# Will this change to a Trainium2 kernel pass its check?

The kernel runs 3 model parts in a row (fnetl, yuan, dsdec) on the 8 cores of one Trainium2 chip. It is written with Tile and Bass and kept as a source tree under src/, which a build step joins into one file. The check builds it, runs it in the instruction-level simulator with the race detector on, and compares the outputs with a reference. The source before the change passes.

## The change

~~~diff
--- a/src/dsdec/loads.py
+++ b/src/dsdec/loads.py
@@ -15,11 +15,9 @@
     return Load(place, kit.arena[place], kit.arena[place][:], kit.ins[name][:, :, :].rearrange("(k p) h e -> p k (h e)", k=KC))
 def first(kit):
     a, ins, out = kit.arena, kit.ins, []
-    for b in (2, 0, 1):
-        out += sequence(kit, b)
-    out += angles(kit) + [latent(kit, "WUK", "dsdec_w_uk"), latent(kit, "WUV", "dsdec_w_uv")]
-    out += layout.load(kit, "WQ3", "dsdec_w_q") + layout.load(kit, "WKV", "dsdec_w_kv")
-    return out + [Load("GCR", a["GCR"], a["GCR"][:, :], ins["dsdec_g_c"][:].unsqueeze(0).to_broadcast([3, 512]))]
+    out += sequence(kit, 2) + sequence(kit, 0) + angles(kit) + [latent(kit, "WUK", "dsdec_w_uk")]
+    out += layout.load(kit, "WQ3", "dsdec_w_q") + layout.load(kit, "WKV", "dsdec_w_kv") + sequence(kit, 1)
+    return out + [latent(kit, "WUV", "dsdec_w_uv"), Load("GCR", a["GCR"], a["GCR"][:, :], ins["dsdec_g_c"][:].unsqueeze(0).to_broadcast([3, 512]))]
 def rest(kit):
     a, ins = kit.arena, kit.ins
     out = layout.paired(layout.load(kit, "WG3", "dsdec_w_gate", 4), layout.load(kit, "WU3", "dsdec_w_up", 4))
--- a/src/fnetl/loads.py
+++ b/src/fnetl/loads.py
@@ -13,6 +13,6 @@
         for place, name in (("CD", "fnetl_cos_d"), ("SD", "fnetl_sin_d")):
             rows = ins[name][:, :].rearrange("(k p) f -> p k f", k=KP)
             out.append(Load(f"{place}{k}", a[place], a[place][:, k : k + 2, :], rows[:, k : k + 2, :]))
-    out += [constants.load_of(kit, "TABF", constants.tables())] + layout.load(kit, "WU1", "fnetl_w_m0up", 2)
+    out += layout.load(kit, "WU1", "fnetl_w_m0up", 2) + [constants.load_of(kit, "TABF", constants.tables())]
     return out + layout.load(kit, "WD1", "fnetl_w_m0down", 2)
 
--- a/src/fnetl/stage_ffn.py
+++ b/src/fnetl/stage_ffn.py
@@ -7,8 +7,7 @@
 GELU, ALU = mybir.ActivationFunctionType.Gelu_apprx_tanh, mybir.AluOpType
 ALL = 8 * HALF
 BIAS_BANK = 7
-EVEN_BANKS, AHEAD = (5, 6, 7, 0, 1, 2, 3, 4), 4
-FIRST_FOLDS = 4
+EVEN_BANKS, AHEAD = (5, 6, 7, 0, 1, 2, 3, 4), 6
 def residual(kit):
     nc, a, dve, pool = kit.nc, kit.arena, kit.dve, kit.pool
     both = a["STAT"][:, 0:KD]
@@ -83,25 +82,26 @@
 def even_up(kit):
     nc, a, pe, act, dve = kit.nc, kit.arena, kit.pe, kit.act, kit.dve
     with kit.section("fnetl_even_up") as s:
-        folds = FoldHalves(kit, ("WK", range(KD)), ("WQ", range(FIRST_FOLDS)))
-        up(kit, EVEN, (4, 5, 6, 7), lambda m: folds.steps(3))
-        kit.stream.feed(until="WV", after=(pe, 3))
+        folds = FoldHalves(kit, ("WK", range(KD)))
+        up(kit, EVEN, (4, 5, 6, 7), lambda m: folds.steps(2))
+        kit.stream.feed(until="WQ", after=(pe, 3))
         nc.scalar.preload_act_table_set(norm.TABLES)
         s.ends_all(pe, act)
         s.last()
         s.ends(pe, *a.get("IN1", "WU1"))
-        s.ends(act, *a.get("H1", "STAT", "WK", "WQ", "FOLD", "YGA"))
-        s.ends(dve, *a.get("YGA", "WK", "WQ", "FOLD"))
-def even_down_ahead(kit):
-    for m in range(0, AHEAD, 2):
+        s.ends(act, *a.get("H1", "STAT", "WK", "FOLD", "YGA"))
+        s.ends(dve, *a.get("YGA", "WK", "FOLD"))
+def even_down_ahead(kit, first, last):
+    for m in range(first, last, 2):
         pair = (m, m + 1)
-        down_products(kit, EVEN, pair, [kit.arena.bank(EVEN_BANKS[n], ALL) for n in pair])
+        kit.pe.tick(down_products(kit, EVEN, pair, [kit.arena.bank(EVEN_BANKS[n], ALL) for n in pair])[-1])
 def even_down(kit):
     a, pe, act, dve = kit.arena, kit.pe, kit.act, kit.dve
     with kit.section("fnetl_even_down") as s:
-        folds = FoldHalves(kit, ("WQ", range(FIRST_FOLDS, KD)))
-        down(kit, s, EVEN, EVEN_BANKS, made=AHEAD, meanwhile=lambda m: folds.steps(1))
-        kit.stream.feed(until="UP1:0", after=(pe, 2))
+        folds = FoldHalves(kit, ("WQ", range(KD)))
+        folds.steps(2)
+        down(kit, s, EVEN, EVEN_BANKS, made=AHEAD, meanwhile=lambda m: folds.steps(2))
+        kit.stream.feed(until="UP0:1", after=(pe, 1))
         s.ends_all(pe, act, dve)
         s.last()
         s.ends(pe, *a.get("H1", "WD1"))
--- a/src/fnetl/stage_norm.py
+++ b/src/fnetl/stage_norm.py
@@ -14,10 +14,10 @@
     with kit.section("fnetl_norm") as s:
         full = summed(kit, s, ODD, "SUM0", (0, 1))
         banks, sums = [[a.bank(bank, 4 * HALF)] for bank in (0, 1)], [a.bank(bank, HALF) for bank in (2, 3)]
-        count, rate = norm.centered(kit, full, banks, sums, vec(kit, "fnetl_g_b0"), tokens=HALF, meanwhile=lambda: stage_ffn.even_down_ahead(kit))
+        count, rate = norm.centered(kit, full, banks, sums, vec(kit, "fnetl_g_b0"), tokens=HALF, meanwhile=lambda: stage_ffn.even_down_ahead(kit, 0, 4))
         act.hold(nc.vector, count)
         dve.chain()
-        enter.run(kit, s, a["CV"][:, :, :HALF], rate, a.bank(4, HALF))
+        enter.run(kit, s, a["CV"][:, :, :HALF], rate, a.bank(4, HALF), lambda: stage_ffn.even_down_ahead(kit, 4, stage_ffn.AHEAD))
         s.last()
         s.ends(pe, *a.get("CB", "IDF", "X1R", "VB", "SQ", "SQ2", "ONES_B", "H1", "WD1"))
         s.ends(act, *a.get("VB", "VS", "CV", "SQ", "LNR", "Y0T", "EPS", "SQ2"))
--- a/src/fnetl/stage_rows.py
+++ b/src/fnetl/stage_rows.py
@@ -8,7 +8,7 @@
 def partial(kit):
     nc, a = kit.nc, kit.arena
     with kit.section("fnetl_dft") as s:
-        kit.stream.feed(until="TABF")
+        kit.stream.feed(until="WU1:0")
         rank = nc.scalar.partition_id()
         rows = kit.ins["fnetl_x"][bass.ds(rank // 2 * (2 * ROWS), 2 * ROWS), :].rearrange("(w p) f -> p w f", w=2)
         kit.stream.aside(nc.scalar, [constants.own_masks(kit, rank * 128), Load("XH", a["XH"], a["XH"][:], rows)], 0)
@@ -24,7 +24,7 @@
 def run(kit):
     nc, a, pe, act, dve, pool = kit.nc, kit.arena, kit.pe, kit.act, kit.dve, kit.pool
     with kit.section("fnetl_rows") as s:
-        kit.stream.feed(until="WU1:1", after=(pool, pool.tick(nc.gpsimd.nop())))
+        kit.stream.feed(until="TABF", after=(pool, pool.tick(nc.gpsimd.nop())))
         banks, full = dft.whole_sums(kit, s, lambda: constants.turn_vectors(kit, 5))
         count, rate = norm.centered(kit, full, banks, [a.bank(4, 80), a.bank(7, 80)], vec(kit, "fnetl_g_a0"), tokens=ROWS)
         act.hold(nc.vector, count)
--- a/src/yuan/enter.py
+++ b/src/yuan/enter.py
@@ -9,7 +9,7 @@
     dve.tick(nc.vector.tensor_tensor(cv, cv, norm.over(rate, KZ), MULT))
     dve.chain()
     return [dve.tick(nc.vector.tensor_tensor(out, cv, norm.along(vec(kit, "fnetl_b_b0"), ROWS), ADD)) for out in outs]
-def run(kit, s, cv, rate, total):
+def run(kit, s, cv, rate, total, meanwhile):
     nc, a, pe, act, dve = kit.nc, kit.arena, kit.pe, kit.act, kit.dve
     squares, z = a["SQ2"][:, 0:KZ, :], part_of(a["Y0T"][:], ODD)
     sent, made = scaled(kit, cv, rate, a["ZR"][:], z)
@@ -17,6 +17,7 @@
     dve.hold(nc.scalar, made)
     act.hold(nc.tensor, act.tick(nc.scalar.activation(squares, z, ACTF.Square)))
     pe.hold(nc.scalar, pe.tick(norm.column_sum(kit, total, squares)))
+    meanwhile()
     norm.inverse_rms(kit, total, ROWS, 1024, place=a["LNZ"])
     s.ends(act, a["LNZ"])
 
--- a/src/yuan/loads.py
+++ b/src/yuan/loads.py
@@ -8,7 +8,7 @@
         for c, name in enumerate(("yuan_cos", "yuan_sin"))
     ]
 def plan(kit):
-    out = layout.load(kit, "WK", "yuan_w_k") + layout.load(kit, "WQ", "yuan_w_q") + angles(kit)
+    out = layout.load(kit, "WK", "yuan_w_k") + angles(kit) + layout.load(kit, "WQ", "yuan_w_q")
     return out + layout.load(kit, "WV", "yuan_w_v") + gate_up(kit, 0)[:2] + layout.load(kit, "WO", "yuan_w_o")
 def gate_up(kit, half):
     gate, up = (layout.load(kit, f"{place}{half}", name, 2, 8 * half) for place, name in (("GATE", "yuan_w_gate"), ("UP", "yuan_w_up")))
~~~

## Review

The diff reorders loads in three plans, moves feed limits, and splits even_down_ahead into two calls. This look starts from the hunk in src/fnetl/stage_ffn.py: how do down, down_products and up use banks, ticks and waits around EVEN_BANKS and AHEAD?

~~~text
$ cat -n src/fnetl/stage_ffn.py | sed -n '1,80p'
1	from concourse import mybir
2	from src.common import constants, evacuate, norm
3	from src.common.constants import vec
4	from src.common.layout import cols
5	from src.fnetl.config import EVEN, HALF, KD, KF, ODD, ROWS, part_of
6	from src.yuan.prepare import FoldHalves
7	GELU, ALU = mybir.ActivationFunctionType.Gelu_apprx_tanh, mybir.AluOpType
8	ALL = 8 * HALF
9	BIAS_BANK = 7
10	EVEN_BANKS, AHEAD = (5, 6, 7, 0, 1, 2, 3, 4), 4
11	FIRST_FOLDS = 4
12	def residual(kit):
13	    nc, a, dve, pool = kit.nc, kit.arena, kit.dve, kit.pool
14	    both = a["STAT"][:, 0:KD]
15	    dve.hold(nc.gpsimd, dve.tick(nc.vector.tensor_tensor(both, vec(kit, "fnetl_b_a0"), vec(kit, "fnetl_b_m0down"), ALU.add)))
16	    for part in (ODD, EVEN):
17	        x, rate = a["X1R"][:, part], part_of(a["LNR"][:, 80 : 80 + ROWS], part)
18	        pool.tick(nc.gpsimd.tensor_tensor(x, part_of(a["CV"][:], part), norm.over(rate, KD), ALU.mult))
19	        pool.chain()
20	        pool.tick(nc.gpsimd.tensor_tensor(x, x, norm.along(both, HALF), ALU.add))
21	def bias_of(kit):
22	    return kit.arena["STAT"][:, KD : KD + KF]
23	def hidden_bias(kit):
24	    nc, a, pe, dve = kit.nc, kit.arena, kit.pe, kit.dve
25	    column, sums = vec(kit, "fnetl_b_a0"), a.bank(BIAS_BANK, KF)
26	    for m in range(KF):
27	        for k in range(KD):
28	            ins = nc.tensor.matmul(sums[:, m : m + 1], a["WU1"][:, k, cols(m)], column[:, k : k + 1], start=k == 0, stop=k == KD - 1)
29	    pe.hold(nc.vector, pe.tick(ins))
30	    return dve.tick(nc.vector.tensor_tensor(bias_of(kit), sums, vec(kit, "fnetl_b_m0up"), ALU.add))
31	def up(kit, part, banks, meanwhile=None):
32	    nc, a, pe, act = kit.nc, kit.arena, kit.pe, kit.act
33	    got, out = a[f"IN{part}"][:].rearrange("p r (k t) -> p r k t", k=KD), a["H1"][:, :, ALL * part : ALL * part + ALL]
34	    filled = []
35	    for m in range(KF):
36	        for k in range(KD):
37	            ins = nc.tensor.matmul(a.bank(banks[m], ALL), a["WU1"][:, k, cols(m)], got[:, :, k, :], start=k == 0, stop=k == KD - 1)
38	            if m == k == 0:
39	                pe.tick(ins)
40	        full = pe.tick(ins)
41	        if meanwhile:
42	            meanwhile(m)
43	        pe.hold(nc.scalar, full)
44	        filled.append(act.tick(nc.scalar.activation(out[:, m, :], a.bank(banks[m], ALL), GELU, bias=bias_of(kit)[:, m : m + 1])))
45	    return filled
46	def down_products(kit, part, blocks, outs, filled=None):
47	    nc, a = kit.nc, kit.arena
48	    hidden = a["H1"][:, :, ALL * part : ALL * part + ALL]
49	    for i, ks in enumerate((range(KF // 2), range(KF // 2, KF))):
50	        done = []
51	        if filled and blocks[0] == 0:
52	            kit.stream.hold(nc.tensor, f"WD1:{i}")
53	        for m, out in zip(blocks, outs):
54	            for k in ks:
55	                if filled and m == 0:
56	                    kit.act.hold(nc.tensor, filled[k])
57	                ins = nc.tensor.matmul(out, a["WD1"][:, k, cols(m)], hidden[:, k, :], start=k == 0, stop=k == KF - 1)
58	            done.append(ins)
59	    return done
60	def down(kit, s, part, banks, filled=None, made=0, meanwhile=None):
61	    def product(blocks, outs):
62	        return down_products(kit, part, blocks, outs, filled)
63	    evacuate.by_receiver(kit, s, KD, banks, product, per_part=KD, tokens=HALF, part=part, made=made, after_pair=meanwhile)
64	def odd(kit):
65	    nc, a, pe, act, dve, pool = kit.nc, kit.arena, kit.pe, kit.act, kit.dve, kit.pool
66	    with kit.section("fnetl_ffn") as s:
67	        residual(kit)
68	        s.ends(pool, a["X1R"])
69	        bias_done = hidden_bias(kit)
70	        constants.cast_tables_rest(kit)
71	        s.ends(dve, *a.get("TABF", "CB"))
72	        nc.scalar.preload_act_table(GELU)
73	        kit.stream.feed(until="CSN", after=(pe, 2))
74	        dve.hold(nc.tensor, bias_done)
75	        filled = up(kit, ODD, (0, 1, 2, 3))
76	        down(kit, s, ODD, (4, 5, 6, 7, 0, 1, 2, 3), filled)
77	        s.ends_all(pe, act, dve)
78	        s.last()
79	        s.ends(pool, *a.get("CV", "STAT", "LNR"))
80	        s.ends(pe, *a.get("IN0", "H1", "WU1", "WD1", "VECB"))
~~~

Lines 1-80 gave the bank map: EVEN_BANKS still puts blocks 4 and 5 in banks 1 and 2, which with AHEAD at 6 are made ahead too, and down hands made to evacuate.by_receiver; lines after 80 are still missing. This look continues the same file: what did even_up, even_down_ahead and even_down wait on and feed before the change?

~~~text
$ cat -n src/fnetl/stage_ffn.py | sed -n '81,125p'
81	        s.ends(act, *a.get("H1", "STAT"))
82	        s.ends(dve, *a.get("STAT", "VECB"))
83	def even_up(kit):
84	    nc, a, pe, act, dve = kit.nc, kit.arena, kit.pe, kit.act, kit.dve
85	    with kit.section("fnetl_even_up") as s:
86	        folds = FoldHalves(kit, ("WK", range(KD)), ("WQ", range(FIRST_FOLDS)))
87	        up(kit, EVEN, (4, 5, 6, 7), lambda m: folds.steps(3))
88	        kit.stream.feed(until="WV", after=(pe, 3))
89	        nc.scalar.preload_act_table_set(norm.TABLES)
90	        s.ends_all(pe, act)
91	        s.last()
92	        s.ends(pe, *a.get("IN1", "WU1"))
93	        s.ends(act, *a.get("H1", "STAT", "WK", "WQ", "FOLD", "YGA"))
94	        s.ends(dve, *a.get("YGA", "WK", "WQ", "FOLD"))
95	def even_down_ahead(kit):
96	    for m in range(0, AHEAD, 2):
97	        pair = (m, m + 1)
98	        down_products(kit, EVEN, pair, [kit.arena.bank(EVEN_BANKS[n], ALL) for n in pair])
99	def even_down(kit):
100	    a, pe, act, dve = kit.arena, kit.pe, kit.act, kit.dve
101	    with kit.section("fnetl_even_down") as s:
102	        folds = FoldHalves(kit, ("WQ", range(FIRST_FOLDS, KD)))
103	        down(kit, s, EVEN, EVEN_BANKS, made=AHEAD, meanwhile=lambda m: folds.steps(1))
104	        kit.stream.feed(until="UP1:0", after=(pe, 2))
105	        s.ends_all(pe, act, dve)
106	        s.last()
107	        s.ends(pe, *a.get("H1", "WD1"))
108	        s.ends(act, *a.get("WQ", "FOLD", "YGA"))
109	        s.ends(dve, *a.get("YGA", "WQ", "FOLD"))
~~~

The diff moves the limits of kit.stream.feed in fnetl_dft, fnetl_rows, even_up and even_down, and stage_ffn.py line 73 also feeds until CSN after a count. This look follows kit.stream: what does feed do with until, after and a limit already passed or missing?

~~~text
$ cat -n src/common/stream.py | sed -n '1,80p'
1	from collections import namedtuple
2	RING = 7
3	Load = namedtuple("Load", "key target dst src")
4	Ticket = namedtuple("Ticket", "section sem value")
5	def kilobytes(load):
6	    return load.dst.free_nbytes() / 1024
7	class Stream:
8	    def __init__(self, tc):
9	        self.nc = tc.nc
10	        self.sems = [tc.alloc_semaphore(f"stream_{i}") for i in range(RING)]
11	        self.counts = [0] * RING
12	        self.turn = 0
13	        self.section = None
14	        self.group = []
15	        self.pending, self.tickets = [], {}
16	        self.sides = [tc.alloc_semaphore(f"stream_side{i}") for i in range(2)]
17	    def enter(self, section):
18	        self.section, self.counts = section, [0] * RING
19	    def plan(self, *lists):
20	        for loads in lists:
21	            self.pending += loads
22	    def feed(self, size=None, *, until=None, after=None):
23	        if after:
24	            after[0].hold(self.nc.sync, after[1])
25	        if until:
26	            size = sum(map(kilobytes, self.pending[: 1 + max(i for i, x in enumerate(self.pending) if x.key == until)]))
27	        while self.pending and size >= kilobytes(self.pending[0]) - 0.01:
28	            load = self.pending.pop(0)
29	            size -= kilobytes(load)
30	            self.start(load)
31	    def aside(self, engine, loads, lane):
32	        for load in loads:
33	            engine.dma_start(load.dst, load.src).then_inc(self.sides[lane], 16)
34	        for load in loads:
35	            self.section.at(self.sides[lane], 16 * len(loads), (load.target,))
36	            self.tickets[load.key] = [Ticket(self.section, self.sides[lane], 16 * len(loads))]
37	    def start(self, load):
38	        engine = self.nc.sync
39	        if self.group and self.group[-1].key != load.key:
40	            self.close()
41	        i = self.turn % RING
42	        if not self.group and self.counts[i]:
43	            engine.wait_ge(self.sems[i], self.counts[i])
44	        engine.dma_start(load.dst, load.src).then_inc(self.sems[i], 16)
45	        self.counts[i] += 16
46	        self.group.append(load)
47	    def close(self):
48	        if self.group:
49	            i = self.turn % RING
50	            self.section.at(self.sems[i], self.counts[i], {id(load.target): load.target for load in self.group}.values())
51	            self.tickets.setdefault(self.group[0].key, []).append(Ticket(self.section, self.sems[i], self.counts[i]))
52	            self.group = []
53	            self.turn += 1
54	    def hold(self, engine, *keys):
55	        self.close()
56	        for ticket in (t for key in keys for t in self.tickets[key]):
57	            if ticket.section is self.section:
58	                engine.wait_ge(ticket.sem, ticket.value)
~~~

The second read showed even_up reading WU1 and feeding until WV; stream.py lines 25-30 raise on a limit no longer pending and lines 54-58 skip tickets of an earlier section. This look follows every feed, hold and ticket of the stream: which keys are held where, and which limits are asked?

~~~text
$ grep -rnE 'stream\.|TABF' src
src/schedule.py:22:    kit.stream.plan(
src/schedule.py:29:    assert not kit.stream.pending, kit.stream.pending[0].key
src/common/section.py:10:        self.kit.stream.enter(self)
src/common/section.py:27:        self.kit.stream.close()
src/common/constants.py:41:    kit.stream.aside(engine, loads, 1)
src/common/constants.py:52:    kit.stream.hold(nc.vector, "MASKS")
src/common/constants.py:60:    kit.stream.hold(nc.tensor, "VECR")
src/common/constants.py:67:    kit.dve.tick(kit.nc.vector.tensor_copy(kit.arena["CB"][:, 128:WIDTH], kit.arena["TABF"][:]))
src/common/plan.py:50:    "TABF": ("C", 8768, (128, 316), f32),
src/fnetl/stage_rows.py:11:        kit.stream.feed(until="TABF")
src/fnetl/stage_rows.py:14:        kit.stream.aside(nc.scalar, [constants.own_masks(kit, rank * 128), Load("XH", a["XH"], a["XH"][:], rows)], 0)
src/fnetl/stage_rows.py:27:        kit.stream.feed(until="WU1:1", after=(pool, pool.tick(nc.gpsimd.nop())))
src/fnetl/stage_ffn.py:52:            kit.stream.hold(nc.tensor, f"WD1:{i}")
src/fnetl/stage_ffn.py:71:        s.ends(dve, *a.get("TABF", "CB"))
src/fnetl/stage_ffn.py:73:        kit.stream.feed(until="CSN", after=(pe, 2))
src/fnetl/stage_ffn.py:88:        kit.stream.feed(until="WV", after=(pe, 3))
src/fnetl/stage_ffn.py:104:        kit.stream.feed(until="UP1:0", after=(pe, 2))
src/fnetl/dft.py:12:    kit.stream.hold(nc.tensor, "CT")
src/fnetl/dft.py:27:    nc, a, pe, act, dve, hold = kit.nc, kit.arena, kit.pe, kit.act, kit.dve, kit.stream.hold
src/fnetl/loads.py:16:    out += [constants.load_of(kit, "TABF", constants.tables())] + layout.load(kit, "WU1", "fnetl_w_m0up", 2)
src/dsdec/stage_cache.py:22:            kit.stream.feed(**fed, after=(pe, pe.n))
src/dsdec/stage_attend.py:96:        kit.stream.feed(until="WD3", after=(kit.pool, kit.pool.tick(nc.gpsimd.nop())))
src/yuan/stage_ffn.py:39:        kit.stream.feed(until="GCR")
src/yuan/stage_ffn.py:42:        kit.stream.hold(nc.tensor, "GATE1:1", "UP1:1")
src/yuan/stage_ffn.py:62:        kit.stream.feed(until="WU3:0", after=(pe, full))
src/yuan/stage_ffn.py:83:        kit.stream.hold(nc.tensor, "WDN")
src/yuan/prepare.py:14:                kit.stream.hold(nc.scalar, place)
~~~

stream.py lines 19-21 build one pending list from plans, in the order the caller passes them. This look asks where plan is called and in which order the stages of fnetl, yuan and dsdec run.

~~~text
$ cat -n src/schedule.py | sed -n '1,80p'
1	from src.common.exchange import gather, scatter, scatter_rows, scatter_tokens, to_partner, to_root
2	from src.common.kit import Kit
3	from src.dsdec import config as dsdec_config
4	from src.dsdec import loads as dsdec_loads
5	from src.dsdec import stage_attend, stage_cache, stage_out, stage_queries
6	from src.dsdec import stage_ffn as dsdec_ffn
7	from src.dsdec import stage_finish as dsdec_finish
8	from src.fnetl import config as fnetl_config
9	from src.fnetl import loads as fnetl_loads
10	from src.fnetl import stage_ffn, stage_norm, stage_rows
11	from src.yuan import config as yuan_config
12	from src.yuan import loads as yuan_loads
13	from src.yuan import prepare, stage_attention, stage_finish
14	from src.yuan import stage_ffn as yuan_ffn
15	from src.yuan import stage_norm as yuan_norm
16	def spec():
17	    return {**fnetl_config.SPEC, **yuan_config.SPEC, **dsdec_config.SPEC}
18	def flat(t):
19	    return t[:].rearrange("p m t -> p (m t)")
20	def run(tc, ins, outs):
21	    kit = Kit(tc, ins, outs)
22	    kit.stream.plan(
23	        fnetl_loads.plan(kit), yuan_loads.plan(kit), yuan_loads.gate_up(kit, 0)[2:], yuan_loads.gate_up(kit, 1),
24	        yuan_loads.down(kit), dsdec_loads.first(kit), dsdec_loads.rest(kit),
25	    )
26	    fnetl(kit)
27	    yuan(kit)
28	    dsdec(kit)
29	    assert not kit.stream.pending, kit.stream.pending[0].key
30	def halves(kit, name):
31	    return (gather(flat(kit.arena[f"{name}{part}"]), kit.arena[f"IN{part}"][:]) for part in range(2))
32	def scatter_parts(kit):
33	    return (scatter(kit.arena[f"OUT{part}"][:], kit.arena[f"SUM{part}"][:]) for part in range(2))
34	def store(kit, engine, out, rows):
35	    for _ in kit.exchange.on_root([engine.engine]):
36	        engine.dma_start(out, rows)
37	def fnetl(kit):
38	    a, exchange = kit.arena, kit.exchange
39	    stage_rows.partial(kit)
40	    exchange.send(to_partner(lambda rank: a["PS"][:, 1 - rank % 2], a["PX"][:]))
41	    stage_rows.run(kit)
42	    exchange.send(*halves(kit, "X1B"))
43	    stage_ffn.odd(kit)
44	    with exchange.over(*a.get("SUM0", "GZ", "RATEZ", "SUME")):
45	        exchange.send(scatter(a["OUT0"][:], a["SUM0"][:]))
46	        stage_ffn.even_up(kit)
47	        prepare.turn_angles(kit, (2, 3))
48	        stage_norm.run(kit)
49	        exchange.send(gather(flat(a["ZR"]), a["GZ"][:]), gather(a["LNZ"][:, 40:80], a["RATEZ"][:]))
50	        stage_ffn.even_down(kit)
51	        exchange.send(scatter(a["OUT1"][:], a["SUME"][:]))
52	def yuan(kit):
53	    a, exchange, send = kit.arena, kit.exchange, kit.exchange.send
54	    with exchange.over(*a.get("SUM0", "SUM1", "IN0", "IN1", "RATE")):
55	        stage_attention.run(kit)
56	        send(*scatter_parts(kit))
57	        stage_norm.even(kit)
58	        yuan_norm.run(kit)
59	        exchange.start(*halves(kit, "H2T"), gather(a["LNR"][:, 80:120], a["RATE"][:]))
60	        stage_norm.even_scaled(kit)
61	        stage_norm.rows(kit, 3)
62	        exchange.arrive(1, block=True)
63	        yuan_ffn.first(kit)
64	        exchange.arrive()
65	    send(to_root(a["Y0R"][:80, :], a["Y0G"][:], lambda r: a["Y0G"][:, r, :]))
66	    store(kit, kit.nc.gpsimd, kit.outs[0][:, :].rearrange("(r p) f -> p r f", r=8), a["Y0G"][:])
67	    yuan_ffn.run(kit)
68	    last_rows = [gather(flat(a[f"P24{part}"]), a[f"GX{part}"][:]) for part in range(2)]
69	    rows = [scatter(a[f"OUT{part}"][:], a[f"IN{part}"][:]) for part in range(2)]
70	    send(*(x for pair in zip(last_rows, rows) for x in pair))
71	def dsdec(kit):
72	    nc, a, send = kit.nc, kit.arena, kit.exchange.send
73	    stage_cache.run(kit)
74	    stage_queries.first(kit)
75	    stage_queries.run(kit)
76	    send(scatter_tokens(a["QS"][:], a["GQ"][:]))
77	    stage_attend.run(kit)
78	    kit.tc.no_sync_barrier()
79	    send(*(scatter_rows(a["CTX"][32 * b : 32 * b + 16, :], a["GC"][8 * b : 8 * b + 8]) for b in range(3)))
80	    stage_out.run(kit)
~~~

The grep showed the feed limit GCR at src/yuan/stage_ffn.py:39 and a hold on GATE1:1 and UP1:1 at line 42; schedule.py:23-24 puts gate_up and down before dsdec first. This look opens that stage: which tiles end where?

~~~text
$ cat -n src/yuan/stage_ffn.py | sed -n '1,80p'
1	from concourse import mybir
2	from src.common import evacuate, norm
3	from src.common.layout import cols
4	from src.yuan.config import FT, KD, LATE, ROWS, T
5	SILU, MULT = mybir.ActivationFunctionType.Silu, mybir.AluOpType.mult
6	BANKS = ((0, 1), (2, 3), (4, 5), (6, 7))
7	SHORT = FT[-1][1]
8	def outputs(kit, m):
9	    count, up_from = FT[m][1], 64 if FT[m][1] <= 64 else 0
10	    gate, up = (kit.arena.bank(bank, T) for bank in BANKS[m % 4])
11	    return gate[:count, :], up[up_from : up_from + count, :]
12	def products(kit, m, *quarters):
13	    a, (first, count), per = kit.arena, FT[m], KD // 4
14	    for quarter in quarters:
15	        half, at = quarter // 2, per * (quarter % 2)
16	        got = a[f"IN{half}"][:].rearrange("p r (k t) -> p r k t", k=KD // 2)
17	        for k in range(at, at + per):
18	            for out, name in zip(outputs(kit, m), ("GATE", "UP")):
19	                ins = kit.nc.tensor.matmul(
20	                    out, a[f"{name}{half}"][:, k, first : first + count], got[:, :, k, :],
21	                    start=quarter == 0 and k == 0, stop=quarter == 3 and k == at + per - 1,
22	                )
23	    return ins
24	def first(kit):
25	    pe = kit.pe
26	    with kit.section("yuan_ffn_first") as s:
27	        kit.pool.hold(kit.nc.sync, kit.pool.tick(kit.nc.gpsimd.nop()))
28	        for m in range(4):
29	            ins = products(kit, m, 0, 1)
30	        pe.hold(kit.nc.gpsimd, pe.tick(ins))
31	        kit.pool.tick(kit.nc.gpsimd.nop())
32	        s.last()
33	        s.ends(pe, *kit.arena.get("IN0", "GATE0", "UP0"))
34	        s.ends_all(pe)
35	def run(kit):
36	    nc, a, pe, act, dve = kit.nc, kit.arena, kit.pe, kit.act, kit.dve
37	    with kit.section("yuan_ffn") as s:
38	        made = []
39	        kit.stream.feed(until="GCR")
40	        for m in range(4):
41	            products(kit, m, 2)
42	        kit.stream.hold(nc.tensor, "GATE1:1", "UP1:1")
43	        for m, (_, count) in enumerate(FT):
44	            if m >= 4:
45	                dve.hold(nc.tensor, made[m - 4])
46	                products(kit, m, 0, 1, 2)
47	            full = pe.tick(products(kit, m, 3))
48	            (gate, up), scaled, gated = outputs(kit, m), a["GT"][:count, m % 2], a["SG"][:count, m % 2, :]
49	            pe.hold(nc.vector, full)
50	            rate = a["RATE"][:count].rearrange("p r t -> p (r t)")
51	            over = dve.tick(nc.vector.tensor_tensor(scaled[:, 0, :], gate, rate, MULT))
52	            dve.tick(nc.vector.tensor_tensor(scaled[:, 1, :], up, rate, MULT))
53	            dve.hold(nc.scalar, over)
54	            act.hold(nc.vector, act.tick(nc.scalar.activation(gated, scaled[:, 0, :], SILU)))
55	            dve.chain()
56	            if m == len(FT) - 1:
57	                nc.vector.tensor_tensor(a["HID"][64 : 64 + count, m, :], gated, scaled[:, 1, :], MULT)
58	            made.append(dve.tick(nc.vector.tensor_tensor(a["HID"][:count, m, :], gated, scaled[:, 1, :], MULT)))
59	        s.ends(act, a["GT"])
60	        s.ends(dve, *a.get("GT", "RATE"))
61	        s.ends(pe, *a.get("IN0", "IN1", "GATE0", "UP0", "GATE1", "UP1"))
62	        kit.stream.feed(until="WU3:0", after=(pe, full))
63	        nc.scalar.preload_act_table_set(norm.TABLES)
64	        def product(blocks, outs):
65	            for m, out in zip(blocks, outs):
66	                for k in range(len(FT) - 1):
67	                    if m == 0:
68	                        dve.hold(nc.tensor, made[k])
69	                    nc.tensor.matmul(out, a["WDN"][:, k, cols(m)], a["HID"][:, k, :], start=k == 0, stop=False)
70	            if blocks[0] == 0:
71	                dve.hold(nc.tensor, made[-1])
72	            return [
73	                nc.tensor.matmul(out, a["WDN"][half, len(FT) - 1, cols(m)], a["HID"][half, len(FT) - 1, :], start=False, stop=True)
74	                for half, m, out in zip((slice(0, SHORT), slice(64, 64 + SHORT)), blocks, outs)
75	            ]
76	        def last_rows(part):
77	            act.hold(nc.vector)
78	            dve.chain()
79	            late = a[f"OUT{part}"][:, 7, :].rearrange("p (m t) -> p m t", m=8)[:, :, LATE:]
80	            dve.tick(nc.vector.tensor_tensor(a[f"P24{part}"][:], late, a["XM"][:, 8 * part : 8 * part + 8, :], mybir.AluOpType.add))
~~~

The grep showed TABF at src/common/plan.py:50 with a region, offset, shape and type. The reordered loads, WU1, TABF, WQ, the yuan angles and the dsdec ones, depend on who shares their bytes: what offsets does this table give?

~~~text
$ cat -n src/common/plan.py | sed -n '1,80p'
1	from concourse import mybir
2	bf, f32 = mybir.dt.bfloat16, mybir.dt.float32
3	REGIONS = {
4	    "K": 7552,
5	    "A": 44032,
6	    "B": 32768,
7	    "C": 24576,
8	    "D": 16384,
9	    "F": 27648,
10	    "H": 12288,
11	    "OUT": 10240,
12	    "IN": 10240,
13	    "W1": 2560,
14	    "W2": 6144,
15	    "W6": 4864,
16	    "W7": 1280,
17	    "W8": 1280,
18	    "W9": 1664,
19	    "W11": 4096,
20	    "W12": 768,
21	    "W13": 2304,
22	}
23	PLACES = {
24	    "CB": ("K", 0, (128, 444), bf),
25	    "ONES_B": ("K", 1280, (128, 128), bf),
26	    "IDF": ("K", 1536, (128, 128), f32),
27	    "VECB": ("K", 2048, (128, 108), bf),
28	    "YGA": ("K", 2272, (128, 16), f32),
29	    "EPS": ("K", 2336, (128, 1), f32),
30	    "TURN3": ("K", 2368, (128, 2), bf),
31	    "COS2": ("K", 2400, (128, 320), bf),
32	    "SIN2": ("K", 3040, (128, 320), bf),
33	    "M3": ("K", 3680, (128, 128), bf),
34	    "STAT": ("K", 4064, (128, 64), f32),
35	    "LNR": ("K", 4320, (128, 160), f32),
36	    "GCR": ("K", 4960, (3, 512), bf),
37	    "QP": ("K", 5984, (128, 5, 3, 32), bf),
38	    "IMW": ("K", 6944, (128, 2, 128), bf),
39	    "MASKS": ("K", 7488, (128, 3), f32),
40	    "X": ("A", 0, (128, 5, 512), bf),
41	    "CD": ("A", 5120, (128, 4, 1024), bf),
42	    "SD": ("A", 13312, (128, 4, 1024), bf),
43	    "CT": ("A", 21504, (80, 2, 2, 640), bf),
44	    "X1R": ("C", 0, (128, 2, 8, 40), f32),
45	    "CTT": ("A", 26624, (128, 5, 320), bf),
46	    "PT": ("A", 29824, (128, 4, 2, 160), bf),
47	    "XH": ("A", 32384, (80, 2, 512), bf),
48	    "PS": ("A", 34432, (128, 2, 8, 80), bf),
49	    "PX": ("W8", 0, (128, 8, 80), bf),
50	    "TABF": ("C", 8768, (128, 316), f32),
51	    "VECR": ("C", 10816, (128, 128), bf),
52	    "CSN": ("C", 11584, (80, 2, 4, 64), bf),
53	    "Y0R": ("W11", 2048, (128, 1024), bf),
54	    "H1": ("C", 12800, (128, 4, 640), bf),
55	    "WU1": ("D", 0, (128, 8, 512), bf),
56	    "WD1": ("D", 8192, (128, 4, 1024), bf),
57	    "FOLD": ("H", 0, (128, 4, 256), bf),
58	    "VS": ("W1", 0, (128, 8, 80), f32),
59	    "CV": ("W2", 0, (128, 8, 80), f32),
60	    "SQ": ("W2", 2560, (128, 8, 80), bf),
61	    "X1B0": ("W2", 3840, (128, 8, 40), bf),
62	    "X1B1": ("W2", 4480, (128, 8, 40), bf),
63	    "VB": ("W7", 0, (128, 8, 80), bf),
64	    "Y0T": ("W8", 0, (128, 8, 80), bf),
65	    "Y0G": ("D", 0, (80, 8, 1024), bf),
66	    "SUME": ("C", 17920, (128, 8, 320), bf),
67	    "CVE": ("C", 7680, (128, 8, 40), f32),
68	    "SQE": ("C", 8960, (128, 8, 40), bf),
69	    "VBE": ("C", 9600, (128, 8, 40), bf),
70	    "VSE": ("C", 10240, (128, 8, 40), f32),
71	    "SUM0": ("H", 2048, (128, 8, 320), bf),
72	    "SUM1": ("H", 7168, (128, 8, 320), bf),
73	    "OUT0": ("OUT", 0, (128, 8, 320), bf),
74	    "OUT1": ("OUT", 5120, (128, 8, 320), bf),
75	    "IN0": ("IN", 0, (128, 8, 320), bf),
76	    "IN1": ("IN", 5120, (128, 8, 320), bf),
77	    "GATE0": ("A", 0, (128, 8, 688), bf),
78	    "UP0": ("A", 11008, (128, 8, 688), bf),
79	    "GATE1": ("A", 22016, (128, 8, 688), bf),
80	    "UP1": ("A", 33024, (128, 8, 688), bf),
~~~

The grep showed prepare.py:14 holding a place for scalar, and the diff folds the whole of WQ in even_down and only WK in even_up. This look asks how FoldHalves steps and where it holds each load.

~~~text
$ cat -n src/yuan/prepare.py | sed -n '1,75p'
1	from concourse import mybir
2	from src.yuan.config import KZ
3	ALU = mybir.AluOpType
4	RING = 4
5	class FoldHalves:
6	    def __init__(self, kit, *pieces):
7	        self.kit, self.todo, self.added = kit, [(place, k) for place, blocks in pieces for k in blocks], []
8	    def steps(self, count):
9	        kit, nc = self.kit, self.kit.nc
10	        for _ in range(min(count, len(self.todo))):
11	            (place, k), n = self.todo.pop(0), len(self.added)
12	            w, high = kit.arena[place], kit.arena["FOLD"][:, n % RING, :]
13	            if k == 0 or n == 0:
14	                kit.stream.hold(nc.scalar, place)
15	            if n >= RING:
16	                kit.dve.hold(nc.scalar, self.added[n - RING])
17	            low, high_gain = (kit.arena["YGA"][:, at : at + 1] for at in (k, k + KZ))
18	            kit.act.hold(nc.vector, kit.act.tick(nc.scalar.mul(high, w[:, k + KZ, :], high_gain)))
19	            self.added.append(kit.dve.tick(nc.vector.scalar_tensor_tensor(w[:, k, :], w[:, k, :], low, high, ALU.mult, ALU.add)))
20	def turn_angles(kit, banks):
21	    nc, a, pe, dve = kit.nc, kit.arena, kit.pe, kit.dve
22	    with kit.section("yuan_angles") as s:
23	        turned = []
24	        for c, bank in enumerate(banks):
25	            out = a.bank(bank, 320)
26	            for i in range(4):
27	                for half in (slice(0, 64), slice(64, 128)):
28	                    ins = nc.tensor.matmul(out[half, 80 * i : 80 * i + 80], a["CSN"][:, c, i, :], a["CB"][:80, :80], start=True, stop=True)
29	            turned.append((out, pe.tick(ins)))
30	        for (out, count), place in zip(turned, a.get("COS2", "SIN2")):
31	            pe.hold(nc.vector, count)
32	            dve.tick(nc.vector.tensor_copy(place[:], out))
33	        s.last()
34	        s.ends(pe, *a.get("CSN", "CB"))
35	        s.ends(dve, *a.get("COS2", "SIN2"))
36	        s.ends_all(pe, dve)
~~~

The table gave regions: GATE0, UP0, GATE1 and UP1 take separate bytes of region A. In src/yuan/stage_ffn.py products reads quarter 2 at line 41 before the hold at line 42. Open hazard: GATE1:0 and UP1:0 may now load there unwaited. What order and keys does gate_up give?

~~~text
$ cat -n src/yuan/loads.py | sed -n '1,30p'
1	from src.common import layout
2	from src.common.stream import Load
3	from src.yuan.config import HID
4	def angles(kit):
5	    csn = kit.arena["CSN"]
6	    return [
7	        Load("CSN", csn, csn[:, c], kit.ins[name][:, :].rearrange("(i p) e -> p i e", i=4))
8	        for c, name in enumerate(("yuan_cos", "yuan_sin"))
9	    ]
10	def plan(kit):
11	    out = layout.load(kit, "WK", "yuan_w_k") + layout.load(kit, "WQ", "yuan_w_q") + angles(kit)
12	    return out + layout.load(kit, "WV", "yuan_w_v") + gate_up(kit, 0)[:2] + layout.load(kit, "WO", "yuan_w_o")
13	def gate_up(kit, half):
14	    gate, up = (layout.load(kit, f"{place}{half}", name, 2, 8 * half) for place, name in (("GATE", "yuan_w_gate"), ("UP", "yuan_w_up")))
15	    return layout.paired(gate, up)
16	def down(kit):
17	    wd, src = kit.arena["WDN"], kit.ins["yuan_w_down"]
18	    out = [Load("WDN", wd, wd[:, k, :], src[128 * k : 128 * k + 128, :]) for k in range(5)]
19	    return out + [Load("WDN", wd, wd[at : at + HID - 640, 5, :], src[640:HID, :]) for at in (0, 64)]
~~~

The FoldHalves lines showed a hold before block 0 of a place and before an object's first fold, and a four-slot FOLD ring guarded by added counts. stream.py passes semaphores, counts and targets to section.at, and the grep listed src/common/section.py lines 10 and 27. Does a section wait on a load by itself before a tile is read?

~~~text
$ cat -n src/common/section.py | sed -n '1,75p'
1	class Section:
2	    def __init__(self, kit, name):
3	        self.kit, self.done = kit, {}
4	        self.guard = kit.tc.tile_critical(name=name, done=self.done)
5	    def __enter__(self):
6	        for line in self.kit.lines:
7	            line.n = 0
8	        self.kit.arena.touched.clear()
9	        self.kit.arena.used.clear()
10	        self.kit.stream.enter(self)
11	        self.guard.__enter__()
12	        return self
13	    def ends(self, line, *tensors):
14	        self.at(line.sem, line.n, tensors)
15	    def ends_all(self, *lines):
16	        for line in lines:
17	            self.ends(line, *(self.kit.arena.banks[i] for i in sorted(self.kit.arena.touched)))
18	    def at(self, sem, value, tensors):
19	        self.done.setdefault((sem, value), []).extend(t[:] for t in tensors)
20	    def last(self):
21	        for line in self.kit.lines:
22	            if line.n:
23	                line.chain()
24	                line.tick(line.engine.nop())
25	                self.at(line.sem, line.n, ())
26	    def __exit__(self, *exc):
27	        self.kit.stream.close()
28	        listed = {t.name for tensors in self.done.values() for t in tensors}
29	        missing = {name for name in self.kit.arena.used if self.kit.arena.placed[name].name not in listed}
30	        assert exc[0] or not missing, f"done= leaves out {sorted(missing)}: the section would drain"
31	        for line in self.kit.lines:
32	            assert exc[0] or not line.n or (line.sem, line.n) in self.done, "last() is missing"
33	        return self.guard.__exit__(*exc)
~~~

Hazards named so far: GATE1:0 and UP1:0 unwaited at line 41 of the yuan feed-forward stage, banks 1 and 2 filled early, TABF arriving later, and reordered dsdec loads. This look asks how layout.load and paired form keys, which settles what falls behind the limit UP0:1.

~~~text
$ grep -rnE 'def (load|paired|cols|load_of)|Load\(|zip\(|return out|parts|per_part|made' src/common
src/common/evacuate.py:2:def by_receiver(kit, s, blocks, banks, product, *, per_part, tokens, part=0, made=0, after_pair=None, after_part=None):
src/common/evacuate.py:12:        full = [pe.tick(ins) for ins in product(pair, outs)] if first >= made else [0, 0]
src/common/evacuate.py:13:        for m, out, count in zip(pair, outs, full):
src/common/evacuate.py:18:            to = fold.part_view(kit, part + m // per_part, per_part)
src/common/evacuate.py:19:            left.append((line, line.tick(copy(to[:, :, m % per_part, :], out.rearrange("p (s t) -> p s t", s=8)))))
src/common/evacuate.py:22:        if first % per_part == per_part - 2:
src/common/evacuate.py:23:            whole = part + first // per_part
src/common/constants.py:31:    return Load("MASKS", kit.arena["MASKS"], kit.arena["MASKS"][:], table[bass.ds(row, 128), :])
src/common/constants.py:35:def load_of(kit, place, values):
src/common/constants.py:36:    return Load(place, kit.arena[place], kit.arena[place][:], kit.nc.inline_tensor(values, name=f"values_{place}")[:, :])
src/common/constants.py:40:        loads.append(Load("VECR", rows, rows[at : at + blocks, :], ins[name][:].rearrange("(r w) -> r w", w=128)))
src/common/layout.py:2:def cols(block):
src/common/layout.py:4:def load(kit, place, name, pieces=1, first=0):
src/common/layout.py:10:        Load(key, a, a[:, i : i + step, :], whole[:, first + i : first + i + step, :])
src/common/layout.py:11:        for key, i in zip(keys, range(0, blocks, step))
src/common/layout.py:13:def paired(first, second):
src/common/layout.py:14:    return [one for pair in zip(first, second) for one in pair]
src/common/exchange.py:39:    def send(self, *parts):
src/common/exchange.py:40:        direct = [part for part in parts if part.direct()]
src/common/exchange.py:42:            with self.over(*(part.dst for part in parts), rooted=len(direct) == len(parts)):
src/common/exchange.py:43:                return self.send(*parts)
src/common/exchange.py:44:        self.start(*(part for part in parts if not part.direct()))
src/common/exchange.py:49:    def start(self, *parts):
src/common/exchange.py:50:        for part in parts:
src/common/exchange.py:59:    def _point_to_point(self, parts):
src/common/exchange.py:63:            for part, arrived in parts:
src/common/exchange.py:69:            for part, arrived in parts:
~~~

layout.py lines 10-14 slice blocks by step and alternate gate with up; section.py shows no wait before a tile is read, though tile_critical was not opened. Thus GATE1:0 and UP1:0 fall behind UP0:1 and start at line 39. How do the libraries report an unordered read beside a DMA write: as a race or an unwritten read?

~~~text
$ grep -rnE 'race.?detect|RaceDetect|[Dd]ata race|[Uu]ninitiali[sz]ed|unwritten' lib/concourse
(library or docs, not printed)
~~~

The check runs with the race detector on, so an unordered read is likely named a race. Does the check on the changed kernel stop at the GATE1 and UP1 reads of src/yuan/stage_ffn.py line 41?

## Verdict

1. The change lowers the feed limit in even_down (src/fnetl/stage_ffn.py:104) from UP1:0 to UP0:1. It also reorders loads, moves folds and makes six blocks ahead.
2. schedule.py:23-24 with yuan/loads.py:12-15 and layout.paired queue GATE0:1, UP0:1, GATE1:0, UP1:0, GATE1:1, UP1:1. The old limit started GATE1:0 and UP1:0 in fnetl_even_down. The new one leaves both pending.
3. The grep for kit.stream over src shows the next feed at src/yuan/stage_ffn.py:39, inside section yuan_ffn, so both loads start there.
4. Lines 40-41 run products(kit, m, 2) on the tensor engine. Quarter 2 gives half 1, at 0, so k starts at 0 in GATE1 and UP1: the first pieces. The hold at line 42 comes later and names GATE1:1 and UP1:1, not the first pieces.
5. Before, the earlier section carried the tickets, and stream.py:57 needs no wait for those. Now the tickets belong to this section and no hold ahead of the quarter 2 products names them. section.py registers counts for tiles in done= and shows no wait for a read within the section. This weighs most: DMA writes and matmul reads are unordered, a data race.
6. FoldHalves holds its place at prepare.py:13-14, but WQ is now fed in even_up and folded in even_down, so stream.py:57 emits no wait for that hold. Banks 1 and 2 filled ahead and the bytes under the reordered dsdec loads remain open, and weigh less.

Forecast: data race.

## The check

~~~text
tile_stack_fnetl_yuan_dsdec.py: 39 modules, 2051 lines
E   concourse.bass_interp.WorkerRaceCondition: Worker process crashed during simulation: 1 (exit code 1), 3 (exit code 1), 6 (exit code 1), 7 (exit code 1)
E   Worker 1 raised bass_rust.RaceCondition: Single-core race (core 0)
E   READ(timed_kernel/GATE1_108) without proper synchronization with prior op WRITE(timed_kernel/GATE1_108) that updates stream_1 to 64, but this READ only waited on stream_1 >= 48. The prior op is SDMA packets on HWDGE queue of SP (qSPDynamicHW) engines 0,1,2,3,4,5,6,7,8,9,10,11,12,13,14,15 (#24 on engine 0).
E   Prior Instruction I-2014 :  SP DMACopy wait:S[stream_1]>=48 out=[dt.bfloat16@timed_kernel/GATE1_108_set:[[5504, 128], [688, 4], [1, 688]]] in=[dt.bfloat16@yuan_w_gate_set+704512:[[688, 128], [88064, 4], [1, 688]]] queue=qSPDynamicHW mode=Copy oob_is_err=True cce_op=AluOpType.bypass single_packet=False ant_dge_precooked=True  update:S[stream_1]+=16 layer=timed_kernel
E   Current Instruction I-2053 :  PE Matmult wait:S[DMAHOSTGEN2_88]>=64 out=[dt.float32@bank0_set:[[512, 128], [1, 320]]] in=[dt.bfloat16@timed_kernel/IN1_708_set:[[2560, 128], [320, 8], [1, 40]], dt.bfloat16@timed_kernel/GATE1_108_set:[[5504, 128], [1, 128]]] start_tensor_calc=False stop_tensor_calc=False tile_size=(128, 128) tile_position=(0, 0)  layer=timed_kernel
E   Prior WRITE AP: PhysicalAccessPattern(ap=[[5504, 128], [688, 4], [1, 688]], offset=0, dtype=dt.bfloat16, dynamic_ap_info=None, memref='timed_kernel/GATE1_108', memsetref='timed_kernel/GATE1_108_set', shape_register=None, bass_ap=None)
E   Current READ AP: PhysicalAccessPattern(ap=[[5504, 128], [1, 128]], offset=0, dtype=dt.bfloat16, dynamic_ap_info=None, memref='timed_kernel/GATE1_108', memsetref='timed_kernel/GATE1_108_set', shape_register=None, bass_ap=None)
E   Shadow view of prior WRITE:952
E   Shadow view of current READ:1027
E   Prior Instruction Traceback:
E     File "test_sim_stack_fnetl_yuan_dsdec.py", line 1161, in test_tile_stack_fnetl_yuan_dsdec
E       _rtest()
E     File "test_sim_stack_fnetl_yuan_dsdec.py", line 867, in test_tile_stack_fnetl_yuan_dsdec
E       _ret = tile_stack_fnetl_yuan_dsdec_kernel(tc, ins, outs)
E     File "src/main.py:5, in tile_stack_fnetl_yuan_dsdec_kernel
E       schedule__run(tc, ins, outs)
E     File "src/schedule.py:27, in schedule__run
E       schedule__yuan(kit)
E     File "src/schedule.py:67, in schedule__yuan
E       yuan_stage_ffn__run(kit)
E     File "src/yuan/stage_ffn.py:39, in yuan_stage_ffn__run
E       kit.stream.feed(until="GCR")
E     File "src/common/stream.py:30, in feed
E       self.start(load)
E     File "src/common/stream.py:44, in start
E       engine.dma_start(load.dst, load.src).then_inc(self.sems[i], 16)
E   Current Instruction Traceback:
E     File "test_sim_stack_fnetl_yuan_dsdec.py", line 1161, in test_tile_stack_fnetl_yuan_dsdec
E       _rtest()
E     File "test_sim_stack_fnetl_yuan_dsdec.py", line 867, in test_tile_stack_fnetl_yuan_dsdec
E       _ret = tile_stack_fnetl_yuan_dsdec_kernel(tc, ins, outs)
E     File "src/main.py:5, in tile_stack_fnetl_yuan_dsdec_kernel
E       schedule__run(tc, ins, outs)
E     File "src/schedule.py:27, in schedule__run
E       schedule__yuan(kit)
E     File "src/schedule.py:67, in schedule__yuan
E       yuan_stage_ffn__run(kit)
E     File "src/yuan/stage_ffn.py:41, in yuan_stage_ffn__run
E       yuan_stage_ffn__products(kit, m, 2)
E     File "src/yuan/stage_ffn.py:19, in yuan_stage_ffn__products
E       ins = kit.nc.tensor.matmul(
E   caused by RuntimeError: in instruction I-2053: OpDebugInfo(OpDebugInfoData { op_name: None, tensorizer_id: None, filename: Some("tile_stack_fnetl_yuan_dsdec.py"), lineno: Some(1842), bass_funcname: Some("yuan_stage_ffn__products"), kernel_name: Some("test_tile_stack_fnetl_yuan_dsdec:timed_kernel"), 
E   (The other workers' errors are in this exception's `raised`, and on stderr.)
1 failed
~~~

## Finding the cause

Yes: the check stopped at line 41, where the matmul read of GATE1 has no wait on the DMA started at line 39. A wait by key needs the piece names to exist for UP1 as well, and layout.load builds them. What keys and block ranges does it give for two pieces?

~~~text
$ cat -n src/common/layout.py | sed -n '1,20p'
1	from src.common.stream import Load
2	def cols(block):
3	    return slice(128 * block, 128 * block + 128)
4	def load(kit, place, name, pieces=1, first=0):
5	    a, src = kit.arena[place], kit.ins[name]
6	    blocks = a.shape[1]
7	    whole, step = src[:, :].rearrange("(k p) f -> p k f", p=128), blocks // pieces
8	    keys = [f"{place}:{i}" for i in range(pieces)] if pieces > 1 else [place]
9	    return [
10	        Load(key, a, a[:, i : i + step, :], whole[:, first + i : first + i + step, :])
11	        for key, i in zip(keys, range(0, blocks, step))
12	    ]
13	def paired(first, second):
14	    return [one for pair in zip(first, second) for one in pair]
~~~

layout.py line 8 names the two pieces GATE1:0, GATE1:1, UP1:0 and UP1:1, and line 10 gives piece 0 blocks 0 to 3 of the 8 in the table, which quarter 2 reads. Does a wait on GATE1:0 and UP1:0 ahead of line 40 let the check pass?

The message names a PE matmul reading GATE1 from products at src/yuan/stage_ffn.py:41, unordered with the SP DMA write of GATE1 that brings stream_1 to 64, started by the feed at line 39. The write covers blocks 0 to 3, so it is piece GATE1:0. The change cut the limit at src/fnetl/stage_ffn.py:104 from UP1:0 to UP0:1; GATE1:0 and UP1:0 follow UP0:1 in the queue, so they start in section yuan_ffn instead of fnetl_even_down. Line 42 holds the second pieces only after the quarter 2 products, so those products read the first pieces without a wait. UP1:0 lacks its wait in the same way.

~~~diff
--- a/src/yuan/stage_ffn.py
+++ b/src/yuan/stage_ffn.py
@@ -37,6 +37,7 @@
     with kit.section("yuan_ffn") as s:
         made = []
         kit.stream.feed(until="GCR")
+        kit.stream.hold(nc.tensor, "GATE1:0", "UP1:0")
         for m in range(4):
             products(kit, m, 2)
         kit.stream.hold(nc.tensor, "GATE1:1", "UP1:1")
~~~

The check likely passes: the tensor engine waits for both first pieces before the quarter 2 products, while the lower feed limit, the new load orders and the six early blocks stay as the change made them. A further fault elsewhere in the change is possible but less likely.

~~~text
tile_stack_fnetl_yuan_dsdec.py: 39 modules, 2052 lines
Relative error of output 0 in the simulator: 3.311e-03
Relative error of output 1 in the simulator: 6.543e-03
Relative error of output 2 in the simulator: 7.509e-03
1 passed
~~~

## Why

The change lowered the feed limit in even_down (src/fnetl/stage_ffn.py) from UP1:0 to UP0:1. GATE1:0 and UP1:0 follow UP0:1 in the queue, so both now start at the feed until GCR in section yuan_ffn of src/yuan/stage_ffn.py. The quarter 2 products of line 41 read these pieces before the existing hold, which names GATE1:1 and UP1:1. The check raised RaceCondition: a PE matmul read GATE1, unordered with the SP DMA write that brings stream_1 to 64. With a hold on GATE1:0 and UP1:0 added after that feed, the check passed; the runs do not isolate UP1:0.

In the source before the change and these runs, the quarter 2 reads held when their first pieces started in an earlier section, or in the same section with a hold before the reads, and failed in the same section without it.

Read before the verdict: src/fnetl/stage_ffn.py:1-80, src/fnetl/stage_ffn.py:81-125, src/common/stream.py:1-80, src/schedule.py:1-80, src/yuan/stage_ffn.py:1-80, src/common/plan.py:1-80, src/yuan/prepare.py:1-75, src/yuan/loads.py:1-30, src/common/section.py:1-75.
